# Will this change to a Trainium2 kernel pass its check?

The kernel runs 3 model parts in a row (glmedge, zamba, falcon3) on the 8 cores of one Trainium2 chip. It is written with Tile and Bass and kept as a source tree under src/, which a build step joins into one file. The check builds it, runs it in the instruction-level simulator with the race detector on, and compares the outputs with a reference. The source before the change passes.

## The change

~~~diff
--- a/src/common/kernel.py
+++ b/src/common/kernel.py
@@ -4,7 +4,6 @@
         self.tc, self.nc, self.ins, self.outs = tc, tc.nc, ins, outs
         self.pe, self.act, self.dve = tc.nc.tensor, tc.nc.scalar, tc.nc.vector
         self.pool, self.sp = tc.nc.gpsimd, tc.nc.sync
-        self.pid = tc.nc.partition_id()
         self.s = sems.allocate(tc)
         self.t, self.placed = arena.place(tc.nc)
         self.psum, self.bank = arena.banks(tc.nc)
--- a/src/common/vectors.py
+++ b/src/common/vectors.py
@@ -11,7 +11,7 @@
     k.sp.dma_start(out=k.t.gain[:], in_=k.ins["glmedge_g_a"].rearrange("(p k) -> p k", k=16)).then_inc(k.s.early, 16)
 def angles(k):
     for tile, name in ((k.t.cosn, "cos"), (k.t.sinn, "sin")):
-        k.sp.dma_start(out=tile[:], in_=k.ins["glmedge_" + name].rearrange("(b p) i -> p b i", p=128)).then_inc(k.s.angles, 16)
+        k.sp.dma_start(out=tile[:], in_=k.ins["glmedge_" + name].rearrange("(p b) i -> p b i", b=3)).then_inc(k.s.angles, 16)
 def load(k):
     t, ins = k.t, k.ins
     put = lambda out, source: k.sp.dma_start(out=out, in_=source).then_inc(k.s.small, 16)
--- a/src/glmedge/attention.py
+++ b/src/glmedge/attention.py
@@ -5,7 +5,7 @@
     t, s, n = k.t, k.s, (b + 1) * 128
     if b == 0:
         k.pe.wait_ge(s.const_pool, consts.MASKS)
-        k.pe.wait_ge(s.tab_act, 2)
+        k.pe.wait_ge(s.prep_dve, 12)
     k.pe.wait_ge(s.qkv_dve, 3 * b + 3)
     for h in range(2):
         ps, u = k.bank[6 + h], 2 * b + h
--- a/src/glmedge/down.py
+++ b/src/glmedge/down.py
@@ -8,7 +8,7 @@
             k.pe.wait_ge(s.full[plan.WD[i]], plan.FULL_WD[i])
         k.pe.wait_ge(s.att_pt, 3)
         k.pe.wait_ge(s.att_mix, 3)
-        k.pe.wait_ge(s.ss_dve, 2)
+        k.pe.wait_ge(s.ss_dve, 3)
     if span[0] == 0:
         k.pe.wait_ge(s.ffn_dve, ffn.READY[b])
     weights = lambda j: stream.view(k, plan.WD[j // 2], 2, 2048)[:, j % 2, :]
--- a/src/glmedge/ffn.py
+++ b/src/glmedge/ffn.py
@@ -18,7 +18,7 @@
     if f == 0:
         k.pe.wait_ge(s.att_act, 6)
     elif f == 1:
-        k.pe.wait_ge(s.ss_dve, 3)
+        k.pe.wait_ge(s.oproj_dve, 9)
     else:
         k.pe.wait_ge(s.ffn_dve, 3 * f - 5 + up)
     k.pe.wait_ge(s.recv[exchange.X1][b], 16)
--- a/src/glmedge/oproj.py
+++ b/src/glmedge/oproj.py
@@ -11,7 +11,7 @@
         k.pe.wait_ge(s.full[plan.WO], 32)
     k.pe.wait_ge(s.v_act, (2, 3, 3)[b])
     if b == 2:
-        k.pe.wait_ge(s.ss_dve, 1)
+        k.pe.wait_ge(s.oproj_dve, 3)
     k.pe.wait_ge(s.recv[exchange.MIX][b], 16)
     heads = exchange.place(k, exchange.MIX, b)
     for m in range(2):
@@ -22,19 +22,21 @@
     t, s, cols, ps = k.t, k.s, slice(b * 128, (b + 1) * 128), bank(k, b)
     k.dve.wait_ge(s.own_pool, 2)
     k.dve.wait_ge(s.oproj_pe, b + 1)
+    k.dve.tensor_tensor(out=t.x1[:, :, cols], in0=ps[:, 0:256].rearrange("p (m t) -> p m t", m=2), in1=t.xT[:, :, cols], op=OP.add).then_inc(s.oproj_dve, 1)
     for m in range(2):
         k.dve.scalar_tensor_tensor(out=t.m_x1[:, b, m * 128:(m + 1) * 128], in0=ps[:, m * 128:(m + 1) * 128], scalar=t.vec[:, vectors.GM + m:vectors.GM + m + 1],
                                    in1=t.xTg[:, m, cols], op0=OP.mult, op1=OP.add).then_inc(s.oproj_dve, 1)
-    k.dve.tensor_tensor(out=t.x1[:, :, cols], in0=ps[:, 0:256].rearrange("p (m t) -> p m t", m=2), in1=t.xT[:, :, cols], op=OP.add).then_inc(s.oproj_dve, 1)
-    k.act.wait_ge(s.oproj_dve, 3 * b + 3)
+    k.act.wait_ge(s.oproj_dve, 3 * b + 1)
     if b == 2:
         k.act.wait_ge(s.ss_pe, 1)
     k.act.activation(_squares(k, b), t.x1[:, :, cols], AF.Square).then_inc(s.oproj_act, 1)
 def hand_over(k, b):
-    s, ps = k.s, bank(k, b)
+    s, ps = k.s, k.bank[1][:, 384 + b:385 + b]
+    if b == 0:
+        k.pe.wait_ge(s.att_mix, 3)
     k.pe.wait_ge(s.oproj_act, b + 1)
-    norm.partial(k, _squares(k, b), ps[:, 256:257])
-    norm.attach(k, b + 1, ps[:, 256:257], k.t.m_x1[:, b, 256:])
+    norm.partial(k, _squares(k, b), ps)
+    norm.attach(k, b + 1, ps, k.t.m_x1[:, b, 256:])
     k.pool.wait_ge(s.ss_dve, b + 1)
     exchange.send(k, exchange.X1, b, k.t.m_x1[:, b, :], s.sent)
 def tell(k):
--- a/src/glmedge/order.py
+++ b/src/glmedge/order.py
@@ -4,57 +4,47 @@
 FRONT, REAR = (0, 1), (2, 3)
 def emit(k):
     clock.keep(k, 24, 7)
-    for b in range(3):
+    for b in range(2):
         prep.transpose(k, b)
         prep.statistics(k, b)
+    qkv.project(k, 0, qkv.K)
+    qkv.project(k, 0, qkv.V)
+    prep.transpose(k, 2)
+    prep.statistics(k, 2)
+    qkv.project(k, 1, qkv.K)
+    qkv.project(k, 1, qkv.V)
+    qkv.project(k, 0, qkv.Q0)
+    qkv.project(k, 0, qkv.Q1)
     prep.double(k)
     prep.turn_tables(k)
     norm.spread(k, 0, 5, 6, 3)
     prep.scale_tables(k)
-    clock.keep(k, 40, 7)
-    for i in range(4):
-        qkv.project(k, 0, i)
     qkv.values(k, 0)
-    qkv.project(k, 1, 0)
+    qkv.project(k, 1, qkv.Q0)
     qkv.rotate(k, 0)
-    qkv.project(k, 1, 1)
-    qkv.project(k, 1, 2)
-    attention.scores(k, 0)
-    attention.exponents(k, 0)
-    attention.divide(k, 0)
-    qkv.project(k, 1, 3)
+    qkv.project(k, 1, qkv.Q1)
     qkv.values(k, 1)
-    qkv.project(k, 2, 0)
+    qkv.project(k, 2, qkv.K)
+    attend(k, 0)
+    qkv.project(k, 2, qkv.V)
     qkv.rotate(k, 1)
     attention.transpose(k, 0)
-    qkv.project(k, 2, 1)
+    qkv.project(k, 2, qkv.Q0)
     attention.mix(k, 0)
-    qkv.project(k, 2, 2)
-    attention.scores(k, 1)
-    attention.exponents(k, 1)
-    attention.divide(k, 1)
-    qkv.project(k, 2, 3)
+    attend(k, 1)
+    qkv.project(k, 2, qkv.Q1)
     qkv.values(k, 2)
-    clock.keep(k, 12, 3)
     attention.transpose(k, 1)
     qkv.rotate(k, 2)
     attention.mix(k, 1)
     prep.own(k)
-    attention.scores(k, 2)
-    attention.exponents(k, 2)
-    attention.divide(k, 2)
-    clock.keep(k, 32, 3)
+    attend(k, 2)
     attention.transpose(k, 2)
     attention.mix(k, 2)
-    oproj.project(k, 0)
-    oproj.residual(k, 0)
-    oproj.project(k, 1)
-    oproj.hand_over(k, 0)
-    oproj.residual(k, 1)
-    oproj.project(k, 2)
-    oproj.hand_over(k, 1)
-    oproj.residual(k, 2)
-    oproj.hand_over(k, 2)
+    for b in range(3):
+        oproj.project(k, b)
+        oproj.residual(k, b)
+        oproj.hand_over(k, b)
     oproj.tell(k)
     feed(k, 0)
     feed(k, 1)
@@ -70,6 +60,10 @@
     down.hand_over(k, 0)
     down.project(k, 2, (1, 2, 3))
     down.add(k, 1)
+def attend(k, b):
+    attention.scores(k, b)
+    attention.exponents(k, b)
+    attention.divide(k, b)
 def feed(k, f):
     if f < 3:
         ffn.statistics(k, f)
--- a/src/glmedge/plan.py
+++ b/src/glmedge/plan.py
@@ -5,7 +5,7 @@
     ("x2", "state", 7680, [128, 2, 384], BF16), ("hid", "message", 12928, [128, 6, 384], BF16),
     ("p", "keys", 0, [128, 6, 384], BF16), ("pT", "keys", 4608, [128, 2, 3, 384], BF16), ("junk", "keys", 9216, [128, 2048], BF16),
     ("cosd", "keys", 13312, [128, 3, 128], BF16), ("sind", "keys", 14080, [128, 3, 128], BF16), ("stat", "keys", 14848, [128, 4, 6], F32),
-    ("cosT", "scratch", 0, [128, 384], F32), ("sinT", "scratch", 1536, [128, 384], F32), ("raw", "scratch", 3072, [128, 2, 3, 128], BF16),
+    ("tables", "scratch", 0, [128, 2, 384], F32), ("raw", "scratch", 3072, [128, 2, 3, 128], BF16),
     ("ra", "scratch", 5632, [128, 3, 128], F32), ("rb", "scratch", 7168, [128, 3, 128], F32), ("rot", "scratch", 8704, [128, 3, 384], BF16),
     ("v", "scratch", 11008, [128, 3, 128], BF16),
     ("gs", "scratch", 0, [128, 2, 384], F32), ("us", "scratch", 3072, [128, 2, 384], F32), ("silu", "scratch", 6144, [128, 2, 384], F32),
--- a/src/glmedge/prep.py
+++ b/src/glmedge/prep.py
@@ -1,6 +1,7 @@
 from src.common import consts, norm, vectors
 from src.common.types import AF, BF16, OP
 from src.glmedge import config
+BANKS = (0, 1, 6, 7)
 def fetch(k, b):
     sem = (k.s.x0, k.s.x1, k.s.x2)[b]
     k.sp.dma_start(out=k.t.x[:, b, :], in_=k.ins["glmedge_x"][b * 128:(b + 1) * 128, :]).then_inc(sem, 16)
@@ -21,9 +22,9 @@
         k.dve.wait_ge(s.tab_dve, 1)
     k.pe.wait_ge((s.x0, s.x1, s.x2)[b], 16)
     for g in range(4):
-        n, half = 4 * b + g, k.bank[g % 2][:].bitcast(BF16)
-        if n >= 2:
-            k.pe.wait_ge(s.prep_dve, n - 1)
+        n, half = 4 * b + g, k.bank[BANKS[g]][:].bitcast(BF16)
+        if n >= 4:
+            k.pe.wait_ge(s.prep_dve, n - 3)
         for i in range(4):
             last = k.pe.transpose(half[:, i * 128:(i + 1) * 128], chunks[:, :, 4 * g + i], t.ident[:])
         last.then_inc(s.prep_pe, 1)
@@ -38,20 +39,19 @@
     k.act.wait_ge(k.s.const_dve, consts.IDENT)
     norm.root(k, slice(b, b + 1), config.FEATURES, config.EPS, 2 * b)
 def scale_tables(k):
-    k.dve.wait_ge(k.s.tab_act, 2)
+    k.dve.wait_ge(k.s.tab_act, 1)
     k.dve.wait_ge(k.s.bc_act, 3)
-    for table in (k.t.cosT, k.t.sinT):
-        k.dve.tensor_tensor(out=table[:], in0=table[:], in1=k.t.bc[:, 0:3, :].rearrange("p b t -> p (b t)"), op=OP.mult).then_inc(k.s.tab_dve, 1)
+    rows = k.t.bc[:, 0:3, :].rearrange("p b t -> p (b t)").unsqueeze(1).to_broadcast([128, 2, 384])
+    k.dve.tensor_tensor(out=k.t.tables[:], in0=k.t.tables[:], in1=rows, op=OP.mult).then_inc(k.s.tab_dve, 1)
 def turn_tables(k):
-    t, s = k.t, k.s
+    t, s, half = k.t, k.s, k.bank[4][:].bitcast(BF16)
     k.pe.wait_ge(s.tab_dve, 3)
-    for i, (bank, of, to) in enumerate(((4, t.cosd, t.cosT), (6, t.sind, t.sinT))):
-        half = k.bank[bank][:].bitcast(BF16)
+    for i, of in enumerate((t.cosd, t.sind)):
         for b in range(3):
-            last = k.pe.transpose(half[:, b * 128:(b + 1) * 128], of[:, b, :], t.ident[:])
-        last.then_inc(s.tab_pe, 1)
-        k.act.wait_ge(s.tab_pe, i + 1)
-        k.act.copy(to[:], half[:, 0:384]).then_inc(s.tab_act, 1)
+            last = k.pe.transpose(half[:, (3 * i + b) * 128:(3 * i + b + 1) * 128], of[:, b, :], t.ident[:])
+    last.then_inc(s.tab_pe, 1)
+    k.act.wait_ge(s.tab_pe, 1)
+    k.act.copy(t.tables[:].rearrange("p i (q b) -> p i b q", b=3), half[:, 0:768].rearrange("p (i b q) -> p i b q", i=2, b=3)).then_inc(s.tab_act, 1)
 def own(k):
     t, s, half = k.t, k.s, k.bank[5][:].bitcast(BF16)
     k.pe.wait_ge(s.small, vectors.SMALL)
--- a/src/glmedge/qkv.py
+++ b/src/glmedge/qkv.py
@@ -1,23 +1,27 @@
 from src.common import consts, matmul, stream
 from src.common.types import AF, OP
 from src.glmedge import plan
+K, Q0, Q1, V = range(4)
 def project(k, b, i):
     t, s, ps = k.t, k.s, k.bank[2 + b % 2]
     kv, q = stream.view(k, plan.WKV, 2, 16, 128), stream.view(k, plan.WQ, 16, 256)
     x, out = t.xg[:, :, b * 128:(b + 1) * 128], ps[:, i * 128:(i + 1) * 128]
-    if i == 0:
+    if i == K:
         if b == 0:
             k.pe.wait_ge(s.full[plan.WKV], 32)
         elif b == 2:
             k.pe.wait_ge(s.v_act, 1)
         k.pe.wait_ge(s.prep_dve, 4 * b + 4)
-    elif (i, b) == (1, 0):
+    elif (i, b) == (Q0, 0):
         k.pe.wait_ge(s.full[plan.WQ], 32)
-    if i < 3:
-        w = kv[:, 0] if i == 0 else q[:, :, i * 128 - 128:i * 128]
-        matmul.run(k, out, [(w[:, c, :], x[:, c, :]) for c in range(16)])
+    if i == V:
+        matmul.run(k, out, [(x[:, c, :], kv[:, 1, c, :]) for c in range(16)])
         return
-    matmul.run(k, out, [(x[:, c, :], kv[:, 1, c, :]) for c in range(16)]).then_inc(s.qkv_pe, 1)
+    w = kv[:, 0] if i == K else q[:, :, i * 128 - 128:i * 128]
+    last = matmul.run(k, out, [(w[:, c, :], x[:, c, :]) for c in range(16)])
+    if i < Q1:
+        return
+    last.then_inc(s.qkv_pe, 1)
     k.act.wait_ge(s.qkv_pe, b + 1)
     if b == 2:
         k.act.wait_ge(s.qkv_dve, 3)
@@ -25,18 +29,18 @@
 def rotate(k, b):
     t, s, ps = k.t, k.s, k.bank[4]
     three, cols = [128, 3, 128], slice(b * 128, (b + 1) * 128)
-    table = lambda a: a[:, cols].unsqueeze(1).to_broadcast(three)
+    table = lambda i: t.tables[:, i, cols].unsqueeze(1).to_broadcast(three)
     k.pe.wait_ge(s.const_dve, consts.PERM)
-    k.pe.wait_ge(s.tab_act, 2)
+    k.pe.wait_ge(s.tab_act, 1)
     k.pe.wait_ge(s.qkv_act, b + 1)
     k.pe.wait_ge(s.qkv_dve, 3 * b)
     k.pe.matmul(ps[:, 0:384], t.perm[:], t.raw[:, b % 2].rearrange("p i t -> p (i t)"), start=True, stop=True).then_inc(s.perm_pe, 1)
     k.dve.wait_ge(s.qkv_act, b + 1)
-    k.dve.wait_ge(s.tab_dve, 5)
+    k.dve.wait_ge(s.tab_dve, 4)
     k.dve.wait_ge(s.qkv_dve, 3 * b)
-    k.dve.tensor_tensor(out=t.ra[:], in0=t.raw[:, b % 2], in1=table(t.cosT), op=OP.mult).then_inc(s.qkv_dve, 1)
+    k.dve.tensor_tensor(out=t.ra[:], in0=t.raw[:, b % 2], in1=table(0), op=OP.mult).then_inc(s.qkv_dve, 1)
     k.dve.wait_ge(s.perm_pe, b + 1)
-    k.dve.tensor_tensor(out=t.rb[:], in0=ps[:, 0:384].rearrange("p (i t) -> p i t", i=3), in1=table(t.sinT), op=OP.mult).then_inc(s.qkv_dve, 1)
+    k.dve.tensor_tensor(out=t.rb[:], in0=ps[:, 0:384].rearrange("p (i t) -> p i t", i=3), in1=table(1), op=OP.mult).then_inc(s.qkv_dve, 1)
     k.dve.wait_ge(s.qkv_dve, 3 * b + 2)
     k.dve.tensor_tensor(out=t.rot[:, :, cols], in0=t.ra[:], in1=t.rb[:], op=OP.add).then_inc(s.qkv_dve, 1)
 def values(k, b):
--- a/src/schedule.py
+++ b/src/schedule.py
@@ -12,13 +12,20 @@
 from src.zamba import prep as zprep
 FRONT, REAR = (0, 1), (2, 3)
 def start(k):
+    kv, q = loads.first(k)
+    o, gate, up = loads.early(k)
+    prep.fetch(k, 0)
     vectors.gain(k)
-    for b in range(3):
-        prep.fetch(k, b)
+    prep.fetch(k, 1)
+    stream.emit(k, [kv])
+    prep.fetch(k, 2)
+    stream.emit(k, [q])
     vectors.angles(k)
-    stream.emit(k, loads.first(k))
+    stream.emit(k, [o, gate])
+    k.pid = k.sp.partition_id()
     vectors.load(k)
-    for layer_loads in (loads.early, zloads.pair, loads.late, vectors.steps, zloads.early, floads.keys, zloads.last, floads.loads, floads.last):
+    stream.emit(k, [up])
+    for layer_loads in (zloads.pair, loads.late, vectors.steps, zloads.early, floads.keys, zloads.last, floads.loads, floads.last):
         stream.emit(k, layer_loads(k))
     k.act.preload_act_table_set(norm.TABLE)
     exchange.enter(k)
~~~

## Review

The change moves bank use, semaphore counts, DMA order, the table layout and partition_id. What is the whole old text of src/glmedge/prep.py, against which the new bank choice and the new tables can be set?

~~~text
$ cat -n src/glmedge/prep.py | sed -n '1,67p'
1	from src.common import consts, norm, vectors
2	from src.common.types import AF, BF16, OP
3	from src.glmedge import config
4	def fetch(k, b):
5	    sem = (k.s.x0, k.s.x1, k.s.x2)[b]
6	    k.sp.dma_start(out=k.t.x[:, b, :], in_=k.ins["glmedge_x"][b * 128:(b + 1) * 128, :]).then_inc(sem, 16)
7	def gain(k):
8	    t, s = k.t, k.s
9	    k.dve.wait_ge(s.early, 16)
10	    k.dve.tensor_copy(t.gainf[:], t.gain[:]).then_inc(s.tab_dve, 1)
11	def double(k):
12	    t, s = k.t, k.s
13	    k.dve.wait_ge(s.angles, 32)
14	    for to, of in ((t.cosd, t.cosn), (t.sind, t.sinn)):
15	        k.dve.tensor_copy(to[:, :, 0:64].rearrange("p b (i two) -> p b i two", two=2), of[:].unsqueeze(3).to_broadcast([128, 3, 32, 2])).then_inc(s.tab_dve, 1)
16	def transpose(k, b):
17	    t, s = k.t, k.s
18	    chunks = t.x[:, b, :].rearrange("p (q k) -> p q k", k=16)
19	    if b == 0:
20	        k.pe.wait_ge(s.const_dve, consts.IDENT)
21	        k.dve.wait_ge(s.tab_dve, 1)
22	    k.pe.wait_ge((s.x0, s.x1, s.x2)[b], 16)
23	    for g in range(4):
24	        n, half = 4 * b + g, k.bank[g % 2][:].bitcast(BF16)
25	        if n >= 2:
26	            k.pe.wait_ge(s.prep_dve, n - 1)
27	        for i in range(4):
28	            last = k.pe.transpose(half[:, i * 128:(i + 1) * 128], chunks[:, :, 4 * g + i], t.ident[:])
29	        last.then_inc(s.prep_pe, 1)
30	        k.dve.wait_ge(s.prep_pe, n + 1)
31	        k.dve.tensor_tensor(out=t.xg[:, 4 * g:4 * g + 4, b * 128:(b + 1) * 128], in0=half[:, 0:512].rearrange("p (i t) -> p i t", i=4),
32	                            in1=t.gainf[:, 4 * g:4 * g + 4].unsqueeze(2).to_broadcast([128, 4, 128]), op=OP.mult).then_inc(s.prep_dve, 1)
33	def statistics(k, b):
34	    k.act.wait_ge((k.s.x0, k.s.x1, k.s.x2)[b], 16)
35	    k.act.wait_ge(k.s.stat_act, b)
36	    k.act.activation(k.t.junk[:], k.t.x[:, b, :], AF.Square, accum_out=k.t.ss[:, b:b + 1]).then_inc(k.s.stat_act, 1)
37	    k.act.wait_ge(k.s.stat_act, b + 1)
38	    k.act.wait_ge(k.s.const_dve, consts.IDENT)
39	    norm.root(k, slice(b, b + 1), config.FEATURES, config.EPS, 2 * b)
40	def scale_tables(k):
41	    k.dve.wait_ge(k.s.tab_act, 2)
42	    k.dve.wait_ge(k.s.bc_act, 3)
43	    for table in (k.t.cosT, k.t.sinT):
44	        k.dve.tensor_tensor(out=table[:], in0=table[:], in1=k.t.bc[:, 0:3, :].rearrange("p b t -> p (b t)"), op=OP.mult).then_inc(k.s.tab_dve, 1)
45	def turn_tables(k):
46	    t, s = k.t, k.s
47	    k.pe.wait_ge(s.tab_dve, 3)
48	    for i, (bank, of, to) in enumerate(((4, t.cosd, t.cosT), (6, t.sind, t.sinT))):
49	        half = k.bank[bank][:].bitcast(BF16)
50	        for b in range(3):
51	            last = k.pe.transpose(half[:, b * 128:(b + 1) * 128], of[:, b, :], t.ident[:])
52	        last.then_inc(s.tab_pe, 1)
53	        k.act.wait_ge(s.tab_pe, i + 1)
54	        k.act.copy(to[:], half[:, 0:384]).then_inc(s.tab_act, 1)
55	def own(k):
56	    t, s, half = k.t, k.s, k.bank[5][:].bitcast(BF16)
57	    k.pe.wait_ge(s.small, vectors.SMALL)
58	    for m in range(2):
59	        for b in range(3):
60	            k.pe.transpose(half[:, m * 384 + b * 128:m * 384 + (b + 1) * 128], t.xown[:, b, m * 128:(m + 1) * 128], t.ident[:])
61	    vectors.turn(k, half[:, 768:800])
62	    k.act.wait_ge(s.vec_pe, 1)
63	    k.act.copy(t.vec[:], half[:, 768:800]).then_inc(s.own_act, 1)
64	    k.act.copy(t.xT[:], half[:, 0:768].rearrange("p (m t) -> p m t", m=2)).then_inc(s.own_act, 1)
65	    k.pool.wait_ge(s.own_act, 2)
66	    for m in range(2):
67	        k.pool.tensor_scalar(out=t.xTg[:, m, :], in0=t.xT[:, m, :], scalar1=t.vec[:, vectors.GM + m:vectors.GM + m + 1], scalar2=None, op0=OP.mult).then_inc(s.own_pool, 1)
~~~

prep.py shows the old banks 0 and 1 for the x transposes. What are the old bodies of project, rotate and values in src/glmedge/qkv.py, and which counts do they wait on?

~~~text
$ cat -n src/glmedge/qkv.py | sed -n '1,44p'
1	from src.common import consts, matmul, stream
2	from src.common.types import AF, OP
3	from src.glmedge import plan
4	def project(k, b, i):
5	    t, s, ps = k.t, k.s, k.bank[2 + b % 2]
6	    kv, q = stream.view(k, plan.WKV, 2, 16, 128), stream.view(k, plan.WQ, 16, 256)
7	    x, out = t.xg[:, :, b * 128:(b + 1) * 128], ps[:, i * 128:(i + 1) * 128]
8	    if i == 0:
9	        if b == 0:
10	            k.pe.wait_ge(s.full[plan.WKV], 32)
11	        elif b == 2:
12	            k.pe.wait_ge(s.v_act, 1)
13	        k.pe.wait_ge(s.prep_dve, 4 * b + 4)
14	    elif (i, b) == (1, 0):
15	        k.pe.wait_ge(s.full[plan.WQ], 32)
16	    if i < 3:
17	        w = kv[:, 0] if i == 0 else q[:, :, i * 128 - 128:i * 128]
18	        matmul.run(k, out, [(w[:, c, :], x[:, c, :]) for c in range(16)])
19	        return
20	    matmul.run(k, out, [(x[:, c, :], kv[:, 1, c, :]) for c in range(16)]).then_inc(s.qkv_pe, 1)
21	    k.act.wait_ge(s.qkv_pe, b + 1)
22	    if b == 2:
23	        k.act.wait_ge(s.qkv_dve, 3)
24	    k.act.copy(t.raw[:, b % 2], ps[:, 0:384].rearrange("p (i t) -> p i t", i=3)).then_inc(s.qkv_act, 1)
25	def rotate(k, b):
26	    t, s, ps = k.t, k.s, k.bank[4]
27	    three, cols = [128, 3, 128], slice(b * 128, (b + 1) * 128)
28	    table = lambda a: a[:, cols].unsqueeze(1).to_broadcast(three)
29	    k.pe.wait_ge(s.const_dve, consts.PERM)
30	    k.pe.wait_ge(s.tab_act, 2)
31	    k.pe.wait_ge(s.qkv_act, b + 1)
32	    k.pe.wait_ge(s.qkv_dve, 3 * b)
33	    k.pe.matmul(ps[:, 0:384], t.perm[:], t.raw[:, b % 2].rearrange("p i t -> p (i t)"), start=True, stop=True).then_inc(s.perm_pe, 1)
34	    k.dve.wait_ge(s.qkv_act, b + 1)
35	    k.dve.wait_ge(s.tab_dve, 5)
36	    k.dve.wait_ge(s.qkv_dve, 3 * b)
37	    k.dve.tensor_tensor(out=t.ra[:], in0=t.raw[:, b % 2], in1=table(t.cosT), op=OP.mult).then_inc(s.qkv_dve, 1)
38	    k.dve.wait_ge(s.perm_pe, b + 1)
39	    k.dve.tensor_tensor(out=t.rb[:], in0=ps[:, 0:384].rearrange("p (i t) -> p i t", i=3), in1=table(t.sinT), op=OP.mult).then_inc(s.qkv_dve, 1)
40	    k.dve.wait_ge(s.qkv_dve, 3 * b + 2)
41	    k.dve.tensor_tensor(out=t.rot[:, :, cols], in0=t.ra[:], in1=t.rb[:], op=OP.add).then_inc(s.qkv_dve, 1)
42	def values(k, b):
43	    k.act.wait_ge(k.s.norm_act, 2 * b + 2)
44	    k.act.activation(k.t.v[:, b, :], k.bank[2 + b % 2][:, 384:512], AF.Copy, scale=k.t.rs[:, b:b + 1]).then_inc(k.s.v_act, 1)
~~~

prep.py shows statistics ending in norm.root. Which engines and semaphores do root, spread, partial and attach use in src/common/norm.py?

~~~text
$ cat -n src/common/norm.py | sed -n '1,36p'
1	from src.common.types import AF, F32
2	TABLE = "natural_log_exp_and_others"
3	PLAN = [
4	    ("ss", "state", 13824, [128, 12], F32), ("rs", "state", 13888, [128, 12], F32), ("eight", "state", 13952, [128, 8], F32),
5	    ("bc", "state", 9216, [128, 6, 128], F32),
6	]
7	def eps_tile(k, eps):
8	    return {1e-6: k.t.eps6, 1e-5: k.t.eps5}[eps]
9	def gathered(k, n, parts, width, eps):
10	    k.act.wait_ge(k.s.norm_act, 3 * n - 3)
11	    k.act.activation(k.t.eight[:], parts, AF.Copy, accum_out=k.t.ss[:, n:n + 1]).then_inc(k.s.norm_act, 1)
12	    root(k, slice(n, n + 1), width, eps, 3 * n - 2)
13	def root(k, cols, width, eps, before):
14	    t, s = k.t, k.s
15	    k.act.wait_ge(s.norm_act, before)
16	    k.act.activation(t.rs[:, cols], t.ss[:, cols], AF.Ln, bias=eps_tile(k, eps)[:], scale=1.0 / width).then_inc(s.norm_act, 1)
17	    k.act.wait_ge(s.norm_act, before + 1)
18	    k.act.activation(t.rs[:, cols], t.rs[:, cols], AF.Exp, scale=-0.5).then_inc(s.norm_act, 1)
19	def spread(k, n, bank, ready, count=1, first=0):
20	    t, s, ps = k.t, k.s, k.bank[bank][:, first:first + 128 * count]
21	    k.pe.wait_ge(s.norm_act, ready)
22	    k.pe.wait_ge(s.bc_act, n)
23	    for i in range(count):
24	        last = k.pe.matmul(ps[:, i * 128:(i + 1) * 128], t.rs[:, n + i:n + i + 1].to_broadcast([128, 128]), t.identf[:], start=True, stop=True)
25	    last.then_inc(s.norm_pe, count)
26	    k.act.wait_ge(s.norm_pe, n + count)
27	    k.act.copy(t.bc[:, n % 6:n % 6 + count, :], ps.rearrange("p (i t) -> p i t", i=count)).then_inc(s.bc_act, count)
28	def partial(k, squares, out, last=True):
29	    blocks = squares.shape[1]
30	    for m in range(blocks):
31	        ins = k.pe.matmul(out, squares[:, m, :], k.t.ones[:, 0:1], start=m == 0, stop=m == blocks - 1)
32	    if last:
33	        ins.then_inc(k.s.ss_pe, 1)
34	def attach(k, count, ps, message):
35	    k.dve.wait_ge(k.s.ss_pe, count)
36	    k.dve.tensor_copy(message.bitcast(F32), ps).then_inc(k.s.ss_dve, 1)
~~~

The diff of order.py shows scores, exponents, divide, transpose and mix between the projections. Which banks and which semaphore counts do these use in src/glmedge/attention.py?

~~~text
$ cat -n src/glmedge/attention.py | sed -n '1,53p'
1	from src.common import consts, exchange, softmax
2	from src.common.types import BF16
3	from src.glmedge import config
4	def scores(k, b):
5	    t, s, n = k.t, k.s, (b + 1) * 128
6	    if b == 0:
7	        k.pe.wait_ge(s.const_pool, consts.MASKS)
8	        k.pe.wait_ge(s.tab_act, 2)
9	    k.pe.wait_ge(s.qkv_dve, 3 * b + 3)
10	    for h in range(2):
11	        ps, u = k.bank[6 + h], 2 * b + h
12	        if b > 0:
13	            k.pe.wait_ge(s.att_act, u - 1)
14	        k.pe.matmul(ps[:, :n], t.rot[:, 1 + h, b * 128:(b + 1) * 128], t.rot[:, 0, :n], start=True, stop=False)
15	        k.pe.matmul(ps[:, n - 128:n], t.ident[:], t.mask[:], start=False, stop=True).then_inc(s.att_pe, 1)
16	def exponents(k, b):
17	    t, s, n, two = k.t, k.s, (b + 1) * 128, slice(2 * b, 2 * b + 2)
18	    k.dve.wait_ge(s.att_pe, 2 * b + 2)
19	    softmax.shift(k, k.psum[:, 6:8, 0:n], [t.stat[:, i, two] for i in range(4)], config.SCALE, s.att_max, 2 * b)
20	    k.act.wait_ge(s.att_max, 2 * b + 2)
21	    for u in (2 * b, 2 * b + 1):
22	        softmax.exponent(k, t.p[:, u, :n], k.bank[6 + u % 2][:, :n], t.stat[:, 1, u:u + 1], t.stat[:, 2, u:u + 1], config.SCALE).then_inc(s.att_act, 1)
23	def divide(k, b):
24	    t, s, n, two = k.t, k.s, (b + 1) * 128, slice(2 * b, 2 * b + 2)
25	    k.dve.wait_ge(s.att_act, 2 * b + 2)
26	    rows = [(t.p[:, u, :n], t.stat[:, 3, u:u + 1]) for u in (2 * b, 2 * b + 1)]
27	    softmax.divide(k, rows, [t.stat[:, i, two] for i in range(4)], s.att_dve, 3 * b)
28	def transpose(k, b):
29	    t, s, half = k.t, k.s, k.bank[0][:].bitcast(BF16)
30	    k.pe.wait_ge(s.prep_dve, 12)
31	    k.pe.wait_ge(s.att_pt, b)
32	    for h in range(2):
33	        k.pe.wait_ge(s.att_dve, 3 * b + h + 2)
34	        for r in range(b + 1):
35	            last = k.pe.transpose(half[:, h * 384 + r * 128:h * 384 + (r + 1) * 128], t.p[:, 2 * b + h, r * 128:(r + 1) * 128], t.ident[:])
36	    last.then_inc(s.att_tp, 1)
37	    k.act.wait_ge(s.att_tp, b + 1)
38	    k.act.copy(t.pT[:, :, 0:b + 1, b * 128:(b + 1) * 128], half[:, 0:768].rearrange("p (h r t) -> p h r t", h=2, r=3)[:, :, 0:b + 1, :]).then_inc(s.att_pt, 1)
39	def mix(k, b):
40	    t, s, ps = k.t, k.s, k.bank[1]
41	    k.pe.wait_ge(s.v_act, b + 1)
42	    k.pe.wait_ge(s.att_mix, b)
43	    k.pe.wait_ge(s.att_pt, b + 1)
44	    for h in range(2):
45	        for r in range(b + 1):
46	            last = k.pe.matmul(ps[:, h * 128:(h + 1) * 128], t.v[:, r, :], t.pT[:, h, r, b * 128:(b + 1) * 128], start=r == 0, stop=r == b)
47	    last.then_inc(s.att_pv, 1)
48	    k.act.wait_ge(s.att_pv, b + 1)
49	    k.act.copy(t.m_mix[:, b, :], ps[:, 0:256]).then_inc(s.att_mix, 1)
50	    k.pool.wait_ge(s.att_mix, b + 1)
51	    if b == 0:
52	        k.pool.wait_ge(s.entered, 16)
53	    exchange.send(k, exchange.MIX, b, t.m_mix[:, b, :], s.sent)
~~~

The diff of order.py shows that oproj.project, residual and hand_over were interleaved over blocks. Which banks and counts do they use in src/glmedge/oproj.py, as the change moves the partial sums to bank 1?

~~~text
$ cat -n src/glmedge/oproj.py | sed -n '1,42p'
1	from src.common import exchange, matmul, norm, stream, vectors
2	from src.common.types import AF, OP
3	from src.glmedge import plan
4	def bank(k, b):
5	    return k.bank[3 - b % 2]
6	def _squares(k, b):
7	    return k.t.sq[:, b % 2]
8	def project(k, b):
9	    s, w = k.s, stream.view(k, plan.WO, 16, 256)
10	    if b == 0:
11	        k.pe.wait_ge(s.full[plan.WO], 32)
12	    k.pe.wait_ge(s.v_act, (2, 3, 3)[b])
13	    if b == 2:
14	        k.pe.wait_ge(s.ss_dve, 1)
15	    k.pe.wait_ge(s.recv[exchange.MIX][b], 16)
16	    heads = exchange.place(k, exchange.MIX, b)
17	    for m in range(2):
18	        pairs = [(w[:, c, m * 128:(m + 1) * 128], heads[:, c // 2, c % 2 * 128:c % 2 * 128 + 128]) for c in range(16)]
19	        last = matmul.run(k, bank(k, b)[:, m * 128:(m + 1) * 128], pairs)
20	    last.then_inc(s.oproj_pe, 1)
21	def residual(k, b):
22	    t, s, cols, ps = k.t, k.s, slice(b * 128, (b + 1) * 128), bank(k, b)
23	    k.dve.wait_ge(s.own_pool, 2)
24	    k.dve.wait_ge(s.oproj_pe, b + 1)
25	    for m in range(2):
26	        k.dve.scalar_tensor_tensor(out=t.m_x1[:, b, m * 128:(m + 1) * 128], in0=ps[:, m * 128:(m + 1) * 128], scalar=t.vec[:, vectors.GM + m:vectors.GM + m + 1],
27	                                   in1=t.xTg[:, m, cols], op0=OP.mult, op1=OP.add).then_inc(s.oproj_dve, 1)
28	    k.dve.tensor_tensor(out=t.x1[:, :, cols], in0=ps[:, 0:256].rearrange("p (m t) -> p m t", m=2), in1=t.xT[:, :, cols], op=OP.add).then_inc(s.oproj_dve, 1)
29	    k.act.wait_ge(s.oproj_dve, 3 * b + 3)
30	    if b == 2:
31	        k.act.wait_ge(s.ss_pe, 1)
32	    k.act.activation(_squares(k, b), t.x1[:, :, cols], AF.Square).then_inc(s.oproj_act, 1)
33	def hand_over(k, b):
34	    s, ps = k.s, bank(k, b)
35	    k.pe.wait_ge(s.oproj_act, b + 1)
36	    norm.partial(k, _squares(k, b), ps[:, 256:257])
37	    norm.attach(k, b + 1, ps[:, 256:257], k.t.m_x1[:, b, 256:])
38	    k.pool.wait_ge(s.ss_dve, b + 1)
39	    exchange.send(k, exchange.X1, b, k.t.m_x1[:, b, :], s.sent)
40	def tell(k):
41	    k.pool.wait_ge(k.s.oproj_pe, 3)
42	    exchange.tell(k, 0, exchange.MIX)
~~~

The hazards are list lengths and pid use, bank 1 under the partial sums, bank 4, 6, 7 reuse, counts of tab_dve, tab_act, oproj_dve, table order, and waits in the DMA queue. The change unpacks two loads from loads.first and three from loads.early ahead of any partition id. How many does each return in src/glmedge/loads.py, and do they use pid?

~~~text
$ cat -n src/glmedge/loads.py | sed -n '1,25p'
1	from src.common import exchange, stream
2	from src.glmedge import plan
3	def _w(k, name):
4	    return k.ins["glmedge_" + name]
5	def first(k):
6	    to = stream.view(k, plan.WKV, 2, 16, 128)
7	    kv = (plan.WKV, None, [(to[:, i], _w(k, n).rearrange("(p k) c -> p k c", k=16)) for i, n in enumerate(("w_k", "w_v"))])
8	    to, of = stream.view(k, plan.WQ, 16, 256), _w(k, "w_q").rearrange("(p k) c -> p k c", k=16)
9	    return [kv, (plan.WQ, None, [(to[:, a:a + 8, :], of[:, a:a + 8, :]) for a in (0, 8)])]
10	def _columns(k, first, half):
11	    to, out = stream.area(k, first, 3, 2, 16, 384), []
12	    for i, name in enumerate(("w_gate", "w_up")):
13	        of = _w(k, name).rearrange("(k p) c -> p k c", p=128)[:, :, 384 * half:384 * half + 384]
14	        out.append((first + i, None, [(to[:, i, a:a + 8, :], of[:, a:a + 8, :]) for a in (0, 8)]))
15	    return out
16	def early(k):
17	    to, of = stream.view(k, plan.WO, 16, 256), _w(k, "w_o").rearrange("(k p) c -> p k c", p=128)
18	    return [(plan.WO, None, [(to[:, a:a + 8, :], of[:, a:a + 8, :]) for a in (0, 8)])] + _columns(k, plan.WGU[0], 0)
19	def late(k):
20	    k.sp.wait_ge(k.s.recv[exchange.X1][2], 16)
21	    out, of = _columns(k, plan.WGU[1], 1), _w(k, "w_down").rearrange("(j p) c -> p j c", p=128)
22	    for i, free in enumerate((None, None, (k.s.qkv_pe, 3))):
23	        to = stream.view(k, plan.WD[i], 2, 2048)
24	        out.append((plan.WD[i], free, [(to[:, j], of[:, 2 * i + j]) for j in range(2)]))
25	    return out
~~~

The change deletes pid from src/common/kernel.py and sets it in start on the sync engine. What is the complete list of users of pid in src/?

~~~text
$ grep -rnE 'pid|partition_id' src
src/common/vectors.py:18:    put(t.xown[:], ins["glmedge_x"].rearrange("(b p) d -> p b d", p=128)[:, :, bass.ds(k.pid * 256, 256)])
src/common/vectors.py:23:    taps, pair = ins["zamba_taps"], k.pid // 2
src/common/vectors.py:25:        put(t.rows[TAPS + 4 * b:TAPS + 4 * b + 4, :], taps[:, bass.ds(k.pid * 512 + b * 128, 128)])
src/common/kernel.py:7:        self.pid = tc.nc.partition_id()
src/zamba/loads.py:11:    u, group = k.ins["zamba_w_u"].rearrange("(k p) c -> p k c", p=128), k.pid // 2
src/zamba/loads.py:17:    return _halves(k, plan.V, u[:, :, bass.ds(k.pid * 512, 512)], ((s.qkv_pe, 3), (s.ffn_pe, 6))) + _halves(k, plan.Z, z, (None, None))
~~~

The change moves a wait in src/glmedge/ffn.py to oproj_dve 9. Which banks there follow banks 1, 2 and 3 of the output projection, and what do they wait on?

~~~text
$ cat -n src/glmedge/ffn.py | sed -n '1,42p'
1	from src.common import exchange, matmul, norm, stream
2	from src.common.types import AF, OP
3	from src.glmedge import config, plan
4	STEPS = ((0, 0), (1, 0), (2, 0), (0, 1), (1, 1), (2, 1))
5	READY = (12, 15, 18)
6	BANKS = ((4, 6), (7, 3))
7	def statistics(k, b):
8	    k.act.preload_act_table_set(norm.TABLE)
9	    k.act.wait_ge(k.s.recv[exchange.X1][b], 16)
10	    norm.gathered(k, 3 + b, exchange.sums(k, exchange.X1, b), config.FEATURES, config.EPS)
11	def spread(k, b):
12	    k.pe.wait_ge(k.s.own_act, 2)
13	    norm.spread(k, 3 + b, 5, 3 * b + 9)
14	def project(k, f, up):
15	    s, (b, half) = k.s, STEPS[f]
16	    if f in (0, 3):
17	        k.pe.wait_ge(s.full[plan.WGU[half] + up], 32)
18	    if f == 0:
19	        k.pe.wait_ge(s.att_act, 6)
20	    elif f == 1:
21	        k.pe.wait_ge(s.ss_dve, 3)
22	    else:
23	        k.pe.wait_ge(s.ffn_dve, 3 * f - 5 + up)
24	    k.pe.wait_ge(s.recv[exchange.X1][b], 16)
25	    x, w = exchange.place(k, exchange.X1, b), stream.area(k, plan.WGU[half], 3, 2, 16, 384)
26	    for j in range(3):
27	        pairs = [(w[:, up, c, j * 128:(j + 1) * 128], x[:, c // 2, c % 2 * 128:c % 2 * 128 + 128]) for c in range(16)]
28	        last = matmul.run(k, k.bank[BANKS[f % 2][up]][:, j * 128:(j + 1) * 128], pairs)
29	    last.then_inc(s.ffn_pe, 1)
30	def activate(k, f):
31	    t, s, i, (b, half) = k.t, k.s, f % 2, STEPS[f]
32	    three = lambda a: a.rearrange("p (j t) -> p j t", j=3)
33	    bc = t.bc[:, 3 + b, :].unsqueeze(1).to_broadcast([128, 3, 128])
34	    k.dve.wait_ge(s.bc_act, 4 + b)
35	    for up, to in ((0, t.gs), (1, t.us)):
36	        k.dve.wait_ge(s.ffn_pe, 2 * f + up + 1)
37	        k.dve.tensor_tensor(out=three(to[:, i]), in0=three(k.bank[BANKS[i][up]][:, 0:384]), in1=bc, op=OP.mult).then_inc(s.ffn_dve, 1)
38	    k.act.wait_ge(s.ffn_dve, 3 * f + 1)
39	    k.act.activation(t.silu[:, i], t.gs[:, i], AF.Silu).then_inc(s.ffn_act, 1)
40	    k.dve.wait_ge(s.ffn_act, f + 1)
41	    k.dve.wait_ge(s.ffn_dve, 3 * f + 2)
42	    k.dve.tensor_tensor(out=t.hid[:, 3 * half:3 * half + 3, b * 128:(b + 1) * 128], in0=three(t.silu[:, i]), in1=three(t.us[:, i]), op=OP.mult).then_inc(s.ffn_dve, 1)
~~~

The change raises the ss_dve wait in src/glmedge/down.py from 2 to 3. Which banks does down.project write behind that wait?

~~~text
$ cat -n src/glmedge/down.py | sed -n '1,55p'
1	from src.common import exchange, norm, outputs, partial, stream, vectors
2	from src.common.types import AF, OP
3	from src.glmedge import ffn, plan
4	def project(k, b, span):
5	    t, s = k.t, k.s
6	    if (b, span[0]) == (0, 0):
7	        for i in range(3):
8	            k.pe.wait_ge(s.full[plan.WD[i]], plan.FULL_WD[i])
9	        k.pe.wait_ge(s.att_pt, 3)
10	        k.pe.wait_ge(s.att_mix, 3)
11	        k.pe.wait_ge(s.ss_dve, 2)
12	    if span[0] == 0:
13	        k.pe.wait_ge(s.ffn_dve, ffn.READY[b])
14	    weights = lambda j: stream.view(k, plan.WD[j // 2], 2, 2048)[:, j % 2, :]
15	    features = [t.hid[:, j, b * 128:(b + 1) * 128] for j in range(6)]
16	    partial.groups(k, b, b, span, (0, 1, 2), weights, features, (s.down_pe, s.down_act, s.down_dve))
17	    if span[-1] == 3:
18	        k.pool.wait_ge(s.down_act, 2 * b + 2)
19	        k.pool.wait_ge(s.down_dve, 2 * b + 2)
20	        exchange.send(k, exchange.PART, b, t.m_part[:, b % 2, :, 0:256], s.part_sent[b % 2])
21	def add(k, b):
22	    t, s, cols, ps = k.t, k.s, slice(b * 128, (b + 1) * 128), k.bank[6 + b % 2]
23	    k.pe.wait_ge(s.recv[exchange.PART][b], 16)
24	    k.pe.wait_ge(s.ffn_dve, 17 if b else 14)
25	    if b == 2:
26	        k.pe.wait_ge(s.ss_dve, 4)
27	    partial.add(k, exchange.PART, b, ps[:, 0:256]).then_inc(s.add_pe, 1)
28	    k.dve.wait_ge(s.add_pe, b + 1)
29	    k.dve.tensor_tensor(out=t.x2[:, :, cols], in0=ps[:, 0:256].rearrange("p (m t) -> p m t", m=2), in1=t.x1[:, :, cols], op=OP.add).then_inc(s.x2_dve, 1)
30	    k.dve.wait_ge(s.x2_dve, 3 * b + 1)
31	    for m in range(2):
32	        k.dve.tensor_scalar(out=t.m_x2[:, b, m * 128:(m + 1) * 128], in0=t.x2[:, m, cols], scalar1=t.vec[:, vectors.ZA + m:vectors.ZA + m + 1], scalar2=None, op0=OP.mult).then_inc(s.x2_dve, 1)
33	    k.act.wait_ge(s.x2_dve, 3 * b + 1)
34	    k.act.wait_ge(s.ss_pe, (2, 3, 4)[b])
35	    k.act.activation(t.sq[:, b % 2], t.x2[:, :, cols], AF.Square).then_inc(s.x2_act, 1)
36	def hand_over(k, b):
37	    s, ps = k.s, k.bank[6 + b % 2]
38	    k.pe.wait_ge(s.x2_act, b + 1)
39	    norm.partial(k, k.t.sq[:, b % 2], ps[:, 256:257])
40	    norm.attach(k, 4 + b, ps[:, 256:257], k.t.m_x2[:, b, 256:])
41	    if b == 0:
42	        k.pool.wait_ge(s.credit[0], 16)
43	    k.pool.wait_ge(s.ss_dve, 4 + b)
44	    k.pool.wait_ge(s.x2_dve, 3 * b + 3)
45	    exchange.send(k, exchange.X2, b, k.t.m_x2[:, b, :], s.sent)
46	def store(k, b):
47	    k.pe.wait_ge(k.s.bc_act, (7, 7, 9)[b])
48	    k.pe.wait_ge(k.s.out_act, b)
49	    k.pe.wait_ge(k.s.x2_dve, 3 * b + 1)
50	    outputs.turn(k, 0, b, k.t.x2, k.bank[5][:])
51	    k.pool.wait_ge(k.s.recv[exchange.X2][2], 16)
52	    outputs.send(k, 0, b)
53	def tell(k):
54	    k.pool.wait_ge(k.s.add_pe, 3)
55	    exchange.tell(k, 1, exchange.PART)
~~~

norm.attach and oproj.residual show a lost chain: m_x1 counts 3b+2 and 3b+3 no longer stand before the pool's wait on ss_dve, except by DVE order. src/glmedge/down.py line 44 waits on x2_dve as well. oproj.py and attention.py show exchange.send on the pool. How does send order its read in src/common/exchange.py?

~~~text
$ cat -n src/common/exchange.py | sed -n '1,34p'
1	from src.common.types import BF16, F32, GROUPS, I32
2	MIX, X1, PART, X2, ZPART = range(5)
3	KIND = ("mix", "x1", "part", "x2", "zpart")
4	TO_EACH = (False, False, True, False, True)
5	WIDTH = (256, 258, 258, 258, 258)
6	BYTES = 3 * 3 * 8 * 258 * 2
7	SPARE = 12384
8	CREDITS = 2
9	PLAN = [
10	    ("g_mix", "gather", 0, [128, 3, 8, 256], BF16), ("g_x2", "gather", 0, [128, 3, 8, 258], BF16),
11	    ("g_x1", "gather", 12384, [128, 3, 8, 258], BF16), ("g_part", "gather", 24768, [128, 3, 8, 258], BF16),
12	    ("m_mix", "message", 0, [128, 3, 256], BF16), ("m_x1", "message", 1536, [128, 3, 258], BF16),
13	    ("m_x2", "message", 3104, [128, 3, 258], BF16), ("m_part", "message", 4672, [128, 2, 8, 258], BF16),
14	]
15	def place(k, kind, b):
16	    return (k.t.g_mix, k.t.g_x1, k.t.g_part, k.t.g_x2, k.t.g_part)[kind][:, b]
17	def sums(k, kind, b):
18	    return place(k, kind, b)[:, :, 256:258].bitcast(F32).rearrange("p r o -> p (r o)")
19	def enter(k):
20	    k.pool.remote_sem_update_broadcast(k.s.entered, k.s.told, bir_kernel_barrier=GROUPS)
21	def to_all(k, out, message, here, sent):
22	    k.pool.remote_dma_broadcast_einops(out.bitcast(I32), message.bitcast(I32), remote_sem=here, local_sem=sent, repeat="R p c -> S p R c")
23	def to_columns(k, out, message, here, sent):
24	    k.pool.remote_dma_broadcast_einops(out.bitcast(I32), message.bitcast(I32), remote_sem=here, local_sem=sent, repeat="R p c -> S p (R c)")
25	def to_each(k, out, message, here, sent):
26	    k.pool.remote_dma_broadcast_einops(out.bitcast(I32), message.bitcast(I32), remote_sem=here, local_sem=sent, rearrange="R p S c -> S p R c")
27	def send(k, kind, b, message, sent):
28	    out, here = place(k, kind, b)[:, :, 0:message.shape[-1]], k.s.recv[kind][b]
29	    if TO_EACH[kind]:
30	        to_each(k, out, message, here, sent)
31	    else:
32	        to_all(k, out, message, here, sent)
33	def tell(k, c, kind):
34	    k.pool.remote_sem_update_broadcast(k.s.credit[c], k.s.told, release=[place(k, kind, b) for b in range(3)])
~~~

exchange.py shows send with no wait of its own, so pool reads m_x1 after ss_dve alone. down.py hands bank choice to partial.groups, guarded now by ss_dve 3. Which banks does groups write in src/common/partial.py, and is bank 1 among them?

~~~text
$ cat -n src/common/partial.py | sed -n '1,27p'
1	from src.common import exchange, matmul
2	def groups(k, n, b, span, banks, weights, features, sems):
3	    pe, act, dve = sems
4	    message = k.t.m_part[:, n % 2]
5	    for q in span:
6	        i = 4 * b + q
7	        ps, before = k.bank[banks[i % len(banks)]], i - len(banks)
8	        if before >= 0:
9	            k.pe.wait_ge(act if before % 2 == 0 else dve, before // 2 + 1)
10	        for j in range(4):
11	            cols = slice((4 * q + j) * 128, (4 * q + j + 1) * 128)
12	            last = matmul.run(k, ps[:, j * 128:(j + 1) * 128], [(weights(f)[:, cols], x) for f, x in enumerate(features)])
13	        last.then_inc(pe, 1)
14	        out, of = message[:, 2 * q:2 * q + 2, 0:256], ps[:].rearrange("p (s c) -> p s c", s=2)
15	        engine = k.act if q % 2 == 0 else k.dve
16	        engine.wait_ge(pe, i + 1)
17	        if q < 2 and n >= 2:
18	            engine.wait_ge(k.s.part_sent[n % 2], 16 * (n // 2))
19	        if q % 2 == 0:
20	            k.act.copy(out, of).then_inc(act, 1)
21	        else:
22	            k.dve.tensor_copy(out, of).then_inc(dve, 1)
23	def add(k, kind, b, out):
24	    parts = exchange.place(k, kind, b)
25	    for r in range(8):
26	        last = k.pe.matmul(out, k.t.ident[:], parts[:, r, 0:256], start=r == 0, stop=r == 7)
27	    return last
~~~

partial.py shows groups writing the banks that it is passed; down.py passes 0, 1, 2, behind ss_dve 3 in the change. Whether a later increment covers an earlier write for another engine is not stated. The engine form of partition_id stayed unseen too. Does the changed kernel pass the check?

## Verdict

1. The change reorders loads and projections, spreads the x transposes over four banks, joins the tables and moves the partial sums to bank 1.
2. Banks: transpose n waits for prep_dve n-3, the reader of its bank; scores waits for 12. Rotation waits for tab_act 1 before bank 4. oproj_dve 3 and 9 cover bank 3. att_mix 3 precedes the partial sums; ss_dve 3 precedes down's banks 0 to 2.
3. Counts: tab_dve is 1+2+1 = 4. Q1 comes last in each block, so qkv_pe follows K, V and Q0 and still frees both weight slots.
4. Tables: partition q, index b holds angle 3q+b; the copy writes it to column 3q+b. Values agree.
5. Queues: the early loads carry no wait; pid users follow its assignment. No cycle appears in the PE, ACT and DVE orders. The engine form of partition_id was not seen and stays open.
6. Main risk: residual's old wait, 3b+3, put both m_x1 writes before the send. Now 3b+1 covers x1 alone, and DVE order before attach guards them. Likewise attach(b) precedes x1(b+1), which precedes partial(b+1) in bank 1. Down adds an explicit x2_dve wait. PE groups already signal on their last instruction alone, so a later increment likely covers DVE too. This is open, weighed as safe.

Forecast: passes.

## The check

~~~text
tile_stack_glmedge_zamba_falcon3.py: 46 modules, 1602 lines
Relative error of output 0 in the simulator: 4.443e-03
Relative error of output 1 in the simulator: 6.790e-03
Relative error of output 2 in the simulator: 7.848e-03
1 passed
~~~

## What the pass rests on

The check passed, so no hazard fired. Residual now writes x1 first, and hand_over's PE wait reaches count 3b+1, which is 7 for block 2. Bank 3 is still read by counts 8 and 9. Is ffn.py's wait for oproj_dve 9 what keeps the second FFN step from writing bank 3 meanwhile?

In ffn.project the wait for oproj_dve 9 at step f == 1 guards bank 3, which the up projection of that step writes. DVE reads the bank three times in residual(2), at counts 7, 8 and 9. Through oproj_act 3 PE already knows count 7 alone; the X1 message of block 1, which the step also awaits, was released by ss_dve 2, ahead of those reads. A wait for 7 adds nothing, so the two scalar_tensor_tensor reads and the PE write should stay unordered and the race detector should report bank 3.

~~~diff
--- a/src/glmedge/ffn.py
+++ b/src/glmedge/ffn.py
@@ -18,7 +18,7 @@
     if f == 0:
         k.pe.wait_ge(s.att_act, 6)
     elif f == 1:
-        k.pe.wait_ge(s.oproj_dve, 9)
+        k.pe.wait_ge(s.oproj_dve, 7)
     else:
         k.pe.wait_ge(s.ffn_dve, 3 * f - 5 + up)
     k.pe.wait_ge(s.recv[exchange.X1][b], 16)
~~~

PsumBankConflict: the race detector should stop the run with a conflict in PSUM bank 3 between a PE matmul of ffn.project at f == 1 and a DVE scalar_tensor_tensor of oproj.residual for block 2.

~~~text
tile_stack_glmedge_zamba_falcon3.py: 46 modules, 1602 lines
E   concourse.bass_interp.WorkerRaceCondition: Worker process crashed during simulation: 1 (exit code 1), 2 (exit code 1), 3 (exit code 1), 4 (exit code 1), 5 (exit code 1), 6 (exit code 1), 7 (exit code 1), 8 (exit code 1)
E   Worker 1 raised bass_rust.PsumBankConflict: PSUM bank conflict (core 0): PE WRITE(psum) and the earlier DVE READ(psum) both use PSUM bank 3, partitions 0-31, and nothing orders them: the earlier instruction is DVE instruction #63 and engine PE is only synchronized with DVE instructions through #61. Two engines may not access one 2048-byte PSUM bank within the same 32-partition quadrant at the same time, reads included and whether or not their bytes overlap (here partitions 0-127 on DVE and 0-127 on PE): the bank is one single-ported RAM per partition and the hardware does not arbitrate. On trn2 the NEFF runs to completion and NRT reports TRAINIUM_NC_ERROR_TYPE_PSUM_COLLISION (NRT_EXEC_COMPLETED_WITH_ERR, code 1004), a colliding read can return corrupted data and a colliding Activation or DVE write is mostly dropped; measured for every pairing of a PE write, an Activation read or write and a DVE read or write in one block, clean across quadrants and across banks. Order the two with a semaphore wait, or put them on different banks. (neuron-cc's scheduler fences such pairs, in a pas
E   Prior Instruction I-1024 : DVE TensorScalarPtr out=[dt.bfloat16@timed_kernel/m_x1_123_set+644:[[774, 128], [1, 128]]] in=[dt.float32@psum_set+1664:[[4096, 128], [1, 128]], dt.float32@timed_kernel/vec_106_set+1:[[32, 128], [1, 1]], dt.float32@timed_kernel/xTg_132_set+640:[[768, 128], [1, 128]]] op0=AluOpType.mult reverse0=False op1=AluOpType.add reverse1=False apply_transpose=False is_tensor_scalar_addr=False is_scalar_tensor_tensor=True is_tensor_tensor_scan=False negate_second_output=False  update:S[oproj_dve]++1 layer=timed_kernel
E   Current Instruction I-1223 :  PE Matmult wait:S[recv_x11]>=16 out=[dt.float32@psum_set+1536:[[4096, 128], [1, 128]]] in=[dt.bfloat16@timed_kernel/g_x1_120_set+2064:[[6192, 128], [1, 128]], dt.bfloat16@timed_kernel/weights_126_set+18432:[[45056, 128], [1, 128]]] start_tensor_calc=True stop_tensor_calc=False tile_size=(128, 128) tile_position=(0, 0)  layer=timed_kernel
E   Prior READ AP: PhysicalAccessPattern(ap=[[4096, 128], [1, 128]], offset=1664, dtype=dt.float32, dynamic_ap_info=None, memref='psum', memsetref='psum_set', shape_register=None, bass_ap=None)
E   Current WRITE AP: PhysicalAccessPattern(ap=[[4096, 128], [1, 128]], offset=1536, dtype=dt.float32, dynamic_ap_info=None, memref='psum', memsetref='psum_set', shape_register=None, bass_ap=None)
E   Prior Instruction Traceback:
E     File "test_sim_stack_glmedge_zamba_falcon3.py", line 1161, in test_tile_stack_glmedge_zamba_falcon3
E       _rtest()
E     File "test_sim_stack_glmedge_zamba_falcon3.py", line 867, in test_tile_stack_glmedge_zamba_falcon3
E       _ret = tile_stack_glmedge_zamba_falcon3_kernel(tc, ins, outs)
E     File "src/main.py:16, in tile_stack_glmedge_zamba_falcon3_kernel
E       schedule__run(tc, ins, outs)
E     File "src/schedule.py:146, in schedule__run
E       glmedge_order__emit(k)
E     File "src/glmedge/order.py:46, in glmedge_order__emit
E       glmedge_oproj__residual(k, b)
E     File "src/glmedge/oproj.py:27, in glmedge_oproj__residual
E       k.dve.scalar_tensor_tensor(out=t.m_x1[:, b, m * 128:(m + 1) * 128], in0=ps[:, m * 128:(m + 1) * 128], scalar=t.vec[:, common_vectors__GM + m:common_vectors__GM + m + 1],
E   Current Instruction Traceback:
E     File "test_sim_stack_glmedge_zamba_falcon3.py", line 1161, in test_tile_stack_glmedge_zamba_falcon3
E       _rtest()
E     File "test_sim_stack_glmedge_zamba_falcon3.py", line 867, in test_tile_stack_glmedge_zamba_falcon3
E       _ret = tile_stack_glmedge_zamba_falcon3_kernel(tc, ins, outs)
E     File "src/main.py:16, in tile_stack_glmedge_zamba_falcon3_kernel
E       schedule__run(tc, ins, outs)
E     File "src/schedule.py:146, in schedule__run
E       glmedge_order__emit(k)
E     File "src/glmedge/order.py:50, in glmedge_order__emit
E       glmedge_order__feed(k, 1)
E     File "src/glmedge/order.py:71, in glmedge_order__feed
E       glmedge_ffn__project(k, f, up)
E     File "src/glmedge/ffn.py:28, in glmedge_ffn__project
E       last = common_matmul__run(k, k.bank[glmedge_ffn__BANKS[f % 2][up]][:, j * 128:(j + 1) * 128], pairs)
E     File "src/common/matmul.py:4, in common_matmul__run
E       ins = k.pe.matmul(out, lhsT, rhs, start=first and i == 0, stop=last and i == len(pairs) - 1)
E   (The other workers' errors are in this exception's `raised`, and on stderr.)
1 failed
~~~

## Why

In src/glmedge/oproj.py, residual now writes x1 first, so ACT waits for oproj_dve 3b+1, which is 7 for block 2, while two scalar_tensor_tensor reads of bank 3 follow as counts 8 and 9. In src/glmedge/ffn.py the wait for oproj_dve 9 at f == 1 puts them before that step's PE writes to the bank. With 7 in its place, the run stopped with PsumBankConflict on bank 3: PE was synchronized with DVE through #61, and the read was #63. The runs do not isolate what orders the m_x1 writes before the send, nor attach(b) before the next partial sum in bank 1. In these runs, bank 3 held where the wait ahead of the second FFN step's PE writes covered all three residual reads of block 2, and failed where it covered the first alone.

Read before the verdict: src/glmedge/prep.py:1-67, src/glmedge/qkv.py:1-44, src/common/norm.py:1-36, src/glmedge/attention.py:1-53, src/glmedge/oproj.py:1-42, src/glmedge/loads.py:1-25, src/glmedge/ffn.py:1-42, src/glmedge/down.py:1-55, src/common/exchange.py:1-34, src/common/partial.py:1-27.
